# Will this change to a Trainium2 kernel pass its check?

The kernel runs 3 model parts in a row (w2v, aftf, olmo1) on the 8 cores of one Trainium2 chip. It is written with Tile and Bass and kept as a source tree under src/, which a build step joins into one file. The check builds it, runs it in the instruction-level simulator with the race detector on, and compares the outputs with a reference. The source before the change passes.

## The change

~~~diff
--- a/src/aftf/mlp.py
+++ b/src/aftf/mlp.py
@@ -10,10 +10,11 @@
     def up(self, i):
         nc, ps = self.env.nc, self.ups()
         for k in range(KT):
-            nc.tensor.matmul(ps[:], self.weights.up.view[:, k, i * P : (i + 1) * P], self.h[:, :, k, :], start=k == 0, stop=k == KT - 1)
+            last = nc.tensor.matmul(ps[:], self.weights.up.view[:, k, i * P : (i + 1) * P], self.h[:, :, k, :], start=k == 0, stop=k == KT - 1)
         nc.scalar.activation(self.hid[:, i, :], ps[:], ACT.Gelu_apprx_tanh, bias=self.b_up[:, i : i + 1])
         if i == HID_TILES - 1:
             self.weights.up.done()
+        return last
     def down(self, m):
         nc, ps = self.env.nc, self.downs()
         for i in range(HID_TILES):
--- a/src/aftf/near.py
+++ b/src/aftf/near.py
@@ -19,7 +19,7 @@
         nc.gpsimd.affine_select(near[:], near[:], pattern=pattern, compare_op=ALU.is_ge, fill=0.0, base=0, channel_multiplier=1)
     def turn(self):
         for r in range(TILES):
-            ps = self.env.arena.bank(4 + r % 2, [P, TILES, P], BF16, "near_turn")
+            ps = self.env.arena.bank(3 + r % 2, [P, TILES, P], BF16, "near_turn")
             for t in range(r, TILES):
                 self.env.nc.tensor.transpose(ps[:, t, :], self.rows[:, t, r * P : (r + 1) * P], self.env.consts.identity[:])
             self.env.nc.vector.tensor_copy(self.turned[:, r, r * P :], ps[:, r:, :].rearrange("p t c -> p (t c)"))
--- a/src/common/stream.py
+++ b/src/common/stream.py
@@ -1,5 +1,7 @@
+from concourse import mybir
 from src.common.arena import SLOTS
 from src.common.base import BF16, P
+WAIT = mybir.DependencyInfo(mybir.DependencyClass.Sync, mybir.DependencyReason.DATA)
 SLOT = 4096
 class Block:
     def __init__(self, stream, srcs):
@@ -11,14 +13,17 @@
         return one
     def done(self):
         self.stream.release(self)
-def fetch(env, sem, tile, transfers, queue=None):
+def fetch(env, sem, tile, transfers, queue=None, behind=None):
     with env.tc.tile_critical(name="fetch", done={(sem, 16 * len(transfers)): [tile]}):
+        if behind is not None:
+            env.tc.add_manual_dep(env.tc.active_crit_inst, behind.ins.name, WAIT, reason="gate of the stream")
         for dst, src in transfers:
             (queue or env.nc.sync).dma_start(dst, src).then_inc(sem, 16)
 class Stream:
     def __init__(self, env, slots):
         self.env, self.slots, self.blocks, self.loaded, self.freed = env, slots, [], 0, 0
         self.sems = [env.tc.alloc_semaphore(f"slot{i}") for i in range(SLOTS)]
+        self.gate, self.paused = None, False
     def plan(self, loads):
         new = [Block(self, src if isinstance(src, list) else [src]) for src in loads]
         self.blocks += new
@@ -31,12 +36,22 @@
                 _, k, n = src.shape
                 block.views.append(slot[:, at : at + k * n].rearrange("p (k n) -> p k n", k=k))
                 at += k * n
-            fetch(self.env, self.sems[self.loaded % SLOTS], slot, list(zip(block.views, block.srcs)))
+            fetch(self.env, self.sems[self.loaded % SLOTS], slot, list(zip(block.views, block.srcs)), behind=self.gate)
             self.loaded += 1
     def release(self, block):
         block.over = True
         while self.freed < len(self.blocks) and self.blocks[self.freed].over:
             self.freed += 1
+        if not self.paused:
+            self.fill(self.freed + SLOTS)
+    def pause(self):
+        self.paused = True
+    def more(self, count, gate):
+        self.gate = gate
+        assert self.loaded + count <= self.freed + SLOTS
+        self.fill(self.loaded + count)
+    def resume(self, gate):
+        self.paused, self.gate = False, gate
         self.fill(self.freed + SLOTS)
 def row_tiles(w):
     return w[:, :].rearrange("(k p) n -> p k n", p=P)
--- a/src/olmo1/glu.py
+++ b/src/olmo1/glu.py
@@ -10,7 +10,7 @@
         for side in range(2):
             ps, w = banks[side](), blocks[i // 2 * 2 + side].view
             for k in range(KT2):
-                nc.tensor.matmul(ps[:], w[:, k, c], h[:, k, :], start=k == 0, stop=k == KT2 - 1)
+                last = nc.tensor.matmul(ps[:], w[:, k, c], h[:, k, :], start=k == 0, stop=k == KT2 - 1)
             sides.append(ps)
         silu = silus()
         nc.scalar.activation(silu[:], sides[0][:], ACT.Silu)
@@ -18,7 +18,7 @@
         if i % 2:
             blocks[i - 1].done()
             blocks[i].done()
-        between.get(i, lambda: None)()
+        between.get(i, lambda last: None)(last)
     return out
 def down_product(env, blocks, hid, part, t):
     nc = env.nc
--- a/src/schedule.py
+++ b/src/schedule.py
@@ -58,11 +58,11 @@
         env.cols.load(env, env.hold, 7, "rest", aftf_config.VECTORS + olmo1_config.VECTORS, env.nc.gpsimd)
         held["near"] = Near(env, side)
         held["rows"] = own.load_rows(env, side)
-    attend(env, more_loads, lambda: held["near"].exponentials(), w2v, lands.mix)
+    attend(env, more_loads, w2v, lands.mix)
     env.cols.turn(env, "w2v")
     env.cols.turn(env, "rest")
     near = held["near"]
-    near.turn()
+    near.exponentials()
     tail = arena.space("work")
     z = tail.tile([P, KT, OWN], F32, "w2v_z")
     h2 = tail.tile([P, KT, OWN], BF16, "w2v_h2")
@@ -83,6 +83,7 @@
     mlp(range(0, FULL), every, wide_hids, (0, 1, 2), True).run()
     own.add_bias(env, z)
     mlp(range(FULL, 8), NEXT, hids[NEXT.stop], (0, 1, 2), False).run()
+    env.stream.pause()
     rest = mlp(range(FULL, 8), REST, hids[REST.stop], (0, 1), True)
     output.add_up(env, acc, z, y, NEXT)
     x, a = y[:, :, NEXT], tail.over()
@@ -93,7 +94,9 @@
     norm.mean()
     norm.variance(load, then=tables.GELU)
     aftf_own.gather_norm(env, norm, h, lands.h1)
-    rest.step(10)
+    rest.step(4)
+    near.turn()
+    rest.step(6)
     f = Features(env, a.over(), aftf, lands.h1, near.turned)
     f.keys()
     f.values()
@@ -114,7 +117,8 @@
     flat = "p k t -> p (k t)"
     env.links.gather([(lands.h2[:].rearrange("p r k t -> p r (k t)"), o.h[:].rearrange(flat))], "R p f -> S p R f")
     m = SharedMlp(env, o.space.over(), aftf, lands.h2, env.cols["aftf_b_mup"])
-    for i in range(aftf_config.HID_TILES):
+    env.stream.more(5, m.up(0))
+    for i in range(1, aftf_config.HID_TILES):
         m.up(i)
     for i in range(KT):
         m.down(i)
@@ -133,7 +137,7 @@
     def load_residual():
         held["res"] = finish.residual(env, space, lands.y1)
         env.nc.sync.dma_start(env.outs[1][:, :], lands.y1)
-    hid = glu.hidden(env, space, olmo1.glu, h, {0: send_y1, 1: send_y0, 4: load_residual})
+    hid = glu.hidden(env, space, olmo1.glu, h, {0: lambda _: send_y1(), 1: lambda _: send_y0(), 2: env.stream.resume, 4: lambda _: load_residual()})
     env.links.store(held["sent"], [(env.outs[0][:, :], lands.y0)])
     return space, hid, held["res"]
 def last_part(env, weights, lands, state):
--- a/src/w2v/attend.py
+++ b/src/w2v/attend.py
@@ -1,12 +1,13 @@
 from src.common import tables
 from src.common.base import BF16, CORES, P
+from src.common.warm import warm
 from src.w2v.config import OWN
 from src.w2v.entry import Entry
 from src.w2v.maxima import Maxima
 from src.w2v.mixing import Mixing
 from src.w2v.qkv import Heads, Projection
 PROJECT = [
-    *(("T", 2), ("Q", 0, 0), ("K", 0, 0), ("V", 0, 0), ("T", 3), ("T", 4), ("T", 5), ("Q", 0, 1), ("K", 0, 1), ("V", 0, 1)),
+    *(("Q", 0, 0), ("K", 0, 0), ("V", 0, 0), ("T", 2), ("T", 3), ("T", 4), ("T", 5), ("Q", 0, 1), ("K", 0, 1), ("V", 0, 1)),
     *(("T", 6), ("M", 2), ("T", 7), ("M", 2), ("Q", 1, 0), ("M", 2), ("K", 1, 0), ("M", 2), ("V", 1, 0), ("M", 1), ("T", 8), ("M", 1)),
     *(("R", 0, 0), ("T", 9), ("M", 2), ("M", 2), ("Q", 1, 1), ("M", 2), ("K", 1, 1), ("M", 2), ("M", 2), ("V", 1, 1)),
 ]
@@ -20,10 +21,11 @@
     *(("E", 1, 0, 3), ("E", 1, 0, 4), ("E", 1, 1, 0), ("S", 1, 0), ("E", 1, 1, 1), ("F", 1, 0), ("S", 1, 1), ("E", 1, 1, 2), ("F", 1, 1)),
     *(("E", 1, 1, 3), ("E", 1, 1, 4), ("S", 1, 2), ("S", 1, 3), ("F", 1, 2), ("S", 1, 4), ("F", 1, 3), ("F", 1, 4)),
 ]
-def attend(env, more_loads, between, weights, own):
+def attend(env, more_loads, weights, own):
     tables.switch(env, tables.LOGEXP)
     work, ring = env.arena.space("work"), env.arena.space("ring", skip=env.arena.base_of_slot(8))
     entry = Entry(env, ring)
+    warm(env, 7, 4.5)
     entry.load(0, 2)
     env.stream.fill(1)
     entry.load(2, 5)
@@ -63,7 +65,6 @@
     for name in MIX_FIRST:
         step(name)
     mixing.more_banks()
-    between()
     for name in MIX_SECOND:
         step(name)
     env.links.scatter([(own[:], mix[:])], "R p S a -> S p R a")
~~~

## Review

The diff moves near.exponentials and near.turn, pauses the weight stream and gates its loads in src/schedule.py. What order of steps, spaces and bank users does src/schedule.py set around those hunks?

~~~text
$ cat -n src/schedule.py | sed -n '36,115p'
36	        env.stream = Stream(env, env.arena.space("ring").turns(SLOTS, [P, SLOT], BF16, "slot"))
37	        plan = env.stream.plan
38	        weights = (
39	            w2v_loads.Weights(plan(w2v_loads.loads(ins))),
40	            aftf_loads.Weights(plan(aftf_loads.loads(ins))),
41	            olmo1_loads.Weights(plan(olmo1_loads.loads(ins))),
42	        )
43	        lands = FirstLands(env)
44	        with session(env, lands, 3):
45	            state = first_part(env, weights, lands)
46	        lands = SecondLands(env)
47	        with session(env, lands, 5):
48	            state = second_part(env, weights, lands, state)
49	        lands = LastLands(env)
50	        with session(env, lands, 4):
51	            last_part(env, weights[2], lands, state)
52	def first_part(env, weights, lands):
53	    arena, (w2v, aftf, _) = env.arena, weights
54	    side = arena.space("lands", skip=12 * 1024)
55	    held = {}
56	    def more_loads():
57	        env.cols.load(env, env.hold, 6, "w2v", w2v_config.VECTORS, env.nc.gpsimd)
58	        env.cols.load(env, env.hold, 7, "rest", aftf_config.VECTORS + olmo1_config.VECTORS, env.nc.gpsimd)
59	        held["near"] = Near(env, side)
60	        held["rows"] = own.load_rows(env, side)
61	    attend(env, more_loads, lambda: held["near"].exponentials(), w2v, lands.mix)
62	    env.cols.turn(env, "w2v")
63	    env.cols.turn(env, "rest")
64	    near = held["near"]
65	    near.turn()
66	    tail = arena.space("work")
67	    z = tail.tile([P, KT, OWN], F32, "w2v_z")
68	    h2 = tail.tile([P, KT, OWN], BF16, "w2v_h2")
69	    y = env.hold.tile([P, KT, OWN], BF16, "y0")
70	    every = slice(0, OWN)
71	    hids = {c.stop: tail.turns(4, [P, c.stop - c.start], BF16, f"w2v_hid{c.start}_{c.stop}") for c in (NEXT, REST)}
72	    scratch = tail.over()
73	    zb = scratch.tile([P, KT, OWN], BF16, "w2v_zb")
74	    res = own.residual(env, scratch, *held["rows"])
75	    warm(env, 4, 1.5)
76	    own.out_project(env, w2v.w_o, lands.mix, res, z, zb)
77	    wide_hids = scratch.turns(4, [P, OWN], BF16, "w2v_hid")
78	    own.norm(env, scratch, z, zb, h2)
79	    acc = Accumulators(env, (5, 6, 7), OWN, "w2v_acc")
80	    def mlp(js, cols, hid, banks, release):
81	        ups = arena.banks(banks, [P, cols.stop - cols.start], F32, "w2v_up_ps")
82	        return Pass(env, w2v.mlp, h2[:, :, cols], env.cols["w2v_b_up"], acc, ups, hid, js, cols, release)
83	    mlp(range(0, FULL), every, wide_hids, (0, 1, 2), True).run()
84	    own.add_bias(env, z)
85	    mlp(range(FULL, 8), NEXT, hids[NEXT.stop], (0, 1, 2), False).run()
86	    rest = mlp(range(FULL, 8), REST, hids[REST.stop], (0, 1), True)
87	    output.add_up(env, acc, z, y, NEXT)
88	    x, a = y[:, :, NEXT], tail.over()
89	    load = tables.switch(env, tables.LOGEXP)
90	    norm = aftf_own.first_norm(env, a, x)
91	    h = a.tile([P, KT, 64], BF16, "aftf_h")
92	    mix = a.tile([P, aftf_config.TOKENS], BF16, "aftf_mix")
93	    norm.mean()
94	    norm.variance(load, then=tables.GELU)
95	    aftf_own.gather_norm(env, norm, h, lands.h1)
96	    rest.step(10)
97	    f = Features(env, a.over(), aftf, lands.h1, near.turned)
98	    f.keys()
99	    f.values()
100	    f.gates()
101	    rest.step(2)
102	    f.turns()
103	    rest.step(2)
104	    f.mix(mix[:])
105	    env.links.scatter([(lands.mix1[:], mix[:])], "R p (S a) -> S p R a")
106	    rest.run()
107	    output.add_up(env, acc, z, y, REST)
108	    o = aftf_own.Own(env, a.over(), x, aftf.w_o, lands.mix1)
109	    o.project()
110	    return o, y
111	def second_part(env, weights, lands, state):
112	    (_, aftf, olmo1), (o, y) = weights, state
113	    o.second_norm()
114	    flat = "p k t -> p (k t)"
115	    env.links.gather([(lands.h2[:].rearrange("p r k t -> p r (k t)"), o.h[:].rearrange(flat))], "R p f -> S p R f")
~~~

Lines 54, 59, 64-65 and 97 of src/schedule.py place Near in the lands space at skip 12 * 1024 and hand near.turned to Features; the diff moves turn between rest.step(4) and rest.step(6). Where do near.rows and near.turned lie, and which tiles do exponentials and turn touch?

~~~text
$ cat -n src/aftf/near.py | sed -n '1,30p'
1	from src.common.base import ACT, ALU, AX, BF16, F32, P
2	from src.common.stream import fetch
3	from src.aftf.config import TILES, TOKENS
4	class Near:
5	    def __init__(self, env, space):
6	        self.env = env
7	        self.pos = space.tile([P, TILES, TOKENS], BF16, "pos")
8	        self.rows = space.tile([P, TILES, TOKENS], BF16, "near_rows")
9	        self.top = space.tile([P, TILES], F32, "pos_top")
10	        self.turned = env.hold.tile([P, TILES, TOKENS], BF16, "near_t")
11	        src = env.ins["aftf_pos"][:, :].rearrange("(t p) r -> p t r", p=P)
12	        fetch(env, env.tc.alloc_semaphore("pos"), self.pos, [(self.pos[:], src)], env.nc.gpsimd)
13	    def exponentials(self):
14	        nc, near = self.env.nc, self.rows
15	        nc.vector.tensor_reduce(self.top[:], self.pos[:], axis=AX.X, op=ALU.max, negate=True)
16	        for t in range(TILES):
17	            nc.scalar.activation(near[:, t, :], self.pos[:, t, :], ACT.Exp, bias=self.top[:, t : t + 1])
18	        pattern = [[P, TILES], [-1, TOKENS]]
19	        nc.gpsimd.affine_select(near[:], near[:], pattern=pattern, compare_op=ALU.is_ge, fill=0.0, base=0, channel_multiplier=1)
20	    def turn(self):
21	        for r in range(TILES):
22	            ps = self.env.arena.bank(4 + r % 2, [P, TILES, P], BF16, "near_turn")
23	            for t in range(r, TILES):
24	                self.env.nc.tensor.transpose(ps[:, t, :], self.rows[:, t, r * P : (r + 1) * P], self.env.consts.identity[:])
25	            self.env.nc.vector.tensor_copy(self.turned[:, r, r * P :], ps[:, r:, :].rearrange("p t c -> p (t c)"))
~~~

The diff puts near_turn on banks 3 and 4, while line 79 of src/schedule.py gives banks 5 to 7 to the accumulators. Which code in src/ asks for PSUM banks or arena spaces, and with which numbers and skips?

~~~text
$ grep -rnE '\.banks?\(|\.space\(|Accumulators\(|warm\(|def (over|turns|tile|base_of_slot)|FirstLands|SLOTS' src
src/olmo1/finish.py:14:    ps = env.arena.bank(4 + t, [P, OUT], F32, "share_ps")
src/olmo1/glu.py:7:    banks = [arena.banks((2 * side, 2 * side + 1), [P, TOKENS], F32, f"glu_ps{side}") for side in range(2)]
src/olmo1/glu.py:26:        ps = env.arena.bank(4 * (1 - t % 2) + c, [P, BANK], F32, "down_ps")
src/main.py:5:def tile_stack_w2v_aftf_olmo1_kernel(tc, ins, outs):
src/schedule.py:9:from src.common.arena import SLOTS, Arena
src/schedule.py:15:from src.common.lands import FirstLands, LastLands, SecondLands
src/schedule.py:33:        env.hold = env.arena.space("hold")
src/schedule.py:36:        env.stream = Stream(env, env.arena.space("ring").turns(SLOTS, [P, SLOT], BF16, "slot"))
src/schedule.py:43:        lands = FirstLands(env)
src/schedule.py:54:    side = arena.space("lands", skip=12 * 1024)
src/schedule.py:66:    tail = arena.space("work")
src/schedule.py:75:    warm(env, 4, 1.5)
src/schedule.py:79:    acc = Accumulators(env, (5, 6, 7), OWN, "w2v_acc")
src/schedule.py:81:        ups = arena.banks(banks, [P, cols.stop - cols.start], F32, "w2v_up_ps")
src/schedule.py:124:    space = env.arena.space("work")
src/common/norm.py:30:        self.stat = lambda what: env.arena.bank(bank, [P, self.n], F32, f"{name}_{what}")
src/common/norm.py:44:            warm()
src/common/warm.py:2:def warm(env, bank, us):
src/common/warm.py:5:    ps = env.arena.bank(bank, [P, BANK], F32, "warm_ps")
src/common/arena.py:5:SLOTS = 16
src/common/arena.py:6:ZONES = dict(hold=11 * KIB, lands=24 * KIB + 512, work=44 * KIB, ring=SLOTS * SLOT_BYTES)
src/common/arena.py:20:    def base_of_slot(n):
src/common/arena.py:30:        return Turns(lambda i: self.bank(numbers[i % len(numbers)], shape, dtype, name))
src/common/arena.py:45:    def tile(self, shape, dtype, name):
src/common/arena.py:47:    def turns(self, n, shape, dtype, name):
src/common/arena.py:50:    def over(self):
src/common/stream.py:1:from src.common.arena import SLOTS
src/common/stream.py:21:        self.sems = [env.tc.alloc_semaphore(f"slot{i}") for i in range(SLOTS)]
src/common/stream.py:34:            fetch(self.env, self.sems[self.loaded % SLOTS], slot, list(zip(block.views, block.srcs)))
src/common/stream.py:40:        self.fill(self.freed + SLOTS)
src/common/lands.py:2:class FirstLands:
src/common/lands.py:4:        space = env.arena.space("lands")
src/common/lands.py:12:        nc, space = env.nc, env.arena.space("lands")
src/common/lands.py:22:        space = env.arena.space("lands")
src/common/project.py:6:        self.held = [env.arena.bank(b, [P, self.per, n], F32, f"{name}{i}") for i, b in enumerate(numbers)]
src/common/rows.py:4:    ps = env.arena.bank(bank, [tokens, KT, P], BF16, f"{name}_ps")
src/common/rows.py:11:    ps = env.arena.bank(bank, [P, KT, tokens], BF16, f"{name}_ps")
src/common/columns.py:21:        ps = env.arena.bank(bank, [P, total], BF16, f"turn_{group}")
src/aftf/near.py:22:            ps = self.env.arena.bank(4 + r % 2, [P, TILES, P], BF16, "near_turn")
src/aftf/mlp.py:8:        self.ups = env.arena.banks((2, 3), [P, TOKENS], F32, "aftf_up_ps")
(63 lines in all)
~~~

near.py lines 7 to 10 put pos, near_rows and pos_top in the side space and near_t in hold, and the grep put the placing code in src/common/arena.py. How are offsets, reuse and bank turnover decided there?

~~~text
$ cat -n src/common/arena.py | sed -n '1,80p'
1	from math import prod
2	from concourse import mybir
3	from src.common.base import KIB
4	SLOT_BYTES = 8 * KIB
5	SLOTS = 16
6	ZONES = dict(hold=11 * KIB, lands=24 * KIB + 512, work=44 * KIB, ring=SLOTS * SLOT_BYTES)
7	LIMIT = 207 * KIB + 768
8	ALIGN = 32
9	BANK_BYTES = 2 * KIB
10	class Arena:
11	    def __init__(self, stack, tc):
12	        assert sum(ZONES.values()) <= LIMIT, sum(ZONES.values())
13	        self.sbuf = stack.enter_context(tc.sbuf_pool(name="arena", bufs=1))
14	        self.psum = stack.enter_context(tc.psum_pool(name="banks", bufs=1))
15	        self.base, at = {}, 0
16	        for name, size in ZONES.items():
17	            self.base[name] = at
18	            at += size
19	    @staticmethod
20	    def base_of_slot(n):
21	        return n * SLOT_BYTES
22	    def space(self, zone, skip=0, size=None):
23	        end = self.base[zone] + (ZONES[zone] if size is None else skip + size)
24	        assert end <= self.base[zone] + ZONES[zone]
25	        return Space(self, zone, self.base[zone] + skip, end)
26	    def bank(self, number, shape, dtype, name):
27	        assert number * BANK_BYTES + prod(shape[1:]) * mybir.dt.size(dtype) <= 8 * BANK_BYTES
28	        return self.psum.tile(shape, dtype, name=name, offset=number * BANK_BYTES)
29	    def banks(self, numbers, shape, dtype, name):
30	        return Turns(lambda i: self.bank(numbers[i % len(numbers)], shape, dtype, name))
31	class Turns:
32	    def __init__(self, make):
33	        self.make, self.count = make, 0
34	    def __call__(self):
35	        self.count += 1
36	        return self.make(self.count - 1)
37	class Space:
38	    def __init__(self, arena, zone, at, end):
39	        self.arena, self.zone, self.at, self.end = arena, zone, at, end
40	    def _take(self, shape, dtype):
41	        at, size = self.at, prod(shape[1:]) * mybir.dt.size(dtype)
42	        self.at += -(-size // ALIGN) * ALIGN
43	        assert self.at <= self.end, f"{self.zone}: {self.at - self.end} bytes too many"
44	        return at
45	    def tile(self, shape, dtype, name):
46	        return self.arena.sbuf.tile(shape, dtype, name=name, offset=self._take(shape, dtype))
47	    def turns(self, n, shape, dtype, name):
48	        places = [self._take(shape, dtype) for _ in range(n)]
49	        return Turns(lambda i: self.arena.sbuf.tile(shape, dtype, name=name, offset=places[i % n]))
50	    def over(self):
51	        return Space(self.arena, self.zone, self.at, self.end)
~~~

The bank grep on src/ named Accumulators(env, (5, 6, 7)) and the held banks in src/common/project.py line 6. Which callers fix bank numbers by a Projection, norm, rows or turn call, and which classes hold banks across steps?

~~~text
$ grep -rnE 'numbers|Held|Product|Accumulator|bank|Norm\(|rows\.|\.tile\(\[|\.turns\(|\.over\(' src/aftf
src/aftf/near.py:7:        self.pos = space.tile([P, TILES, TOKENS], BF16, "pos")
src/aftf/near.py:8:        self.rows = space.tile([P, TILES, TOKENS], BF16, "near_rows")
src/aftf/near.py:9:        self.top = space.tile([P, TILES], F32, "pos_top")
src/aftf/near.py:10:        self.turned = env.hold.tile([P, TILES, TOKENS], BF16, "near_t")
src/aftf/near.py:22:            ps = self.env.arena.bank(4 + r % 2, [P, TILES, P], BF16, "near_turn")
src/aftf/mlp.py:6:        self.hid = space.tile([P, HID_TILES, TOKENS], BF16, "aftf_hid")
src/aftf/mlp.py:7:        self.part = space.tile([P, CORES, KT, OWN], BF16, "aftf_part")
src/aftf/mlp.py:8:        self.ups = env.arena.banks((2, 3), [P, TOKENS], F32, "aftf_up_ps")
src/aftf/mlp.py:9:        self.downs = env.arena.banks((4, 2, 3), [P, TOKENS], F32, "aftf_down_ps")
src/aftf/mlp.py:30:        nc, ps = self.env.nc, self.env.arena.bank(4, [P, KT, OWN], F32, "aftf_sum_ps")
src/aftf/own.py:4:from src.common.project import Accumulators, project
src/aftf/own.py:7:    return FeatureNorm(env, space, 3, x, x, EPS, "aftf_fn", env.cols["aftf_g_a"], env.cols["aftf_b_a"])
src/aftf/own.py:20:        self.norm = FeatureNorm(env, space, 4, self.z[:], self.zb, EPS, "aftf_fn2", cols["aftf_g_m"], cols["aftf_b_m"])
src/aftf/own.py:23:        acc = Accumulators(self.env, (3,), OWN, "aftf_o_ps")
src/aftf/features.py:9:        self.rows = {n: space.tile([P, TILES, P], BF16, f"{n}_rows") for n in ("num", "den")}
src/aftf/features.py:10:        self.columns = {n: space.tile([P, 1], F32, n) for n in ("k_top", "k_shift", "half_bq")}
src/aftf/features.py:11:    def _project(self, j, bank):
src/aftf/features.py:12:        ps = self.env.arena.bank(bank, [P, TOKENS], F32, f"aftf_proj{j}")
src/aftf/features.py:32:    def _turn(self, x, name, bank):
src/aftf/features.py:33:        ps = self.env.arena.bank(bank, [P, TILES, P], BF16, f"{name}_turn")
src/aftf/features.py:41:    def _sum(self, name, bank):
src/aftf/features.py:42:        acc = self.env.arena.bank(bank, [P, TOKENS], F32, f"{name}_ps")
~~~

The bank grep showed line 6 of src/common/project.py taking several banks into self.held. When does that class take them and when does it write and close each one?

~~~text
$ cat -n src/common/project.py | sed -n '1,50p'
1	from src.common.base import BANK, F32, KT, P
2	class Accumulators:
3	    def __init__(self, env, numbers, n, name):
4	        self.n, self.per = n, BANK // n
5	        assert len(numbers) * self.per >= KT
6	        self.held = [env.arena.bank(b, [P, self.per, n], F32, f"{name}{i}") for i, b in enumerate(numbers)]
7	    def __getitem__(self, m):
8	        return self.held[m // self.per][:, m % self.per, :]
9	    def opens_bank(self, m):
10	        return m % self.per == 0
11	    def drain(self, fn):
12	        for i, bank in enumerate(self.held):
13	            m = slice(i * self.per, min((i + 1) * self.per, KT))
14	            if m.start < KT:
15	                fn(bank[:, : m.stop - m.start, :], m)
16	def project(env, acc, weights, act):
17	    for m in range(KT):
18	        for k in range(KT):
19	            env.nc.tensor.matmul(acc[m], weights(k)[:, m * P : (m + 1) * P], act(k), start=k == 0, stop=k == KT - 1)
~~~

project.py lines 4 to 6 ask for banks 5, 6 and 7 at schedule.py line 79 and line 107 drains them last, so near_turn on 3 and 4 stays off them. The diff also puts warm on bank 7 and delays T 2 in src/w2v/attend.py: how do its steps map to banks and tiles?

~~~text
$ cat -n src/w2v/attend.py | sed -n '8,75p'
8	PROJECT = [
9	    *(("T", 2), ("Q", 0, 0), ("K", 0, 0), ("V", 0, 0), ("T", 3), ("T", 4), ("T", 5), ("Q", 0, 1), ("K", 0, 1), ("V", 0, 1)),
10	    *(("T", 6), ("M", 2), ("T", 7), ("M", 2), ("Q", 1, 0), ("M", 2), ("K", 1, 0), ("M", 2), ("V", 1, 0), ("M", 1), ("T", 8), ("M", 1)),
11	    *(("R", 0, 0), ("T", 9), ("M", 2), ("M", 2), ("Q", 1, 1), ("M", 2), ("K", 1, 1), ("M", 2), ("M", 2), ("V", 1, 1)),
12	]
13	MIX_FIRST = [
14	    *(("E", 0, 0, 0), ("R", 0, 1), ("E", 0, 0, 1), ("M", 2), ("E", 0, 0, 2), ("M", 2), ("E", 0, 0, 3), ("M", 2), ("E", 0, 0, 4), ("M", 2)),
15	    *(("E", 0, 1, 0), ("M", 2), ("S", 0, 0), ("E", 0, 1, 1), ("M", 2), ("F", 0, 0), ("S", 0, 1), ("R", 1, 0)),
16	    *(("E", 0, 1, 2), ("M", 2), ("F", 0, 1), ("E", 0, 1, 3), ("M", 2), ("E", 0, 1, 4), ("M", 2), ("M", 2), ("S", 0, 2)),
17	]
18	MIX_SECOND = [
19	    *(("E", 1, 0, 0), ("F", 0, 2), ("S", 0, 3), ("E", 1, 0, 1), ("R", 1, 1), ("F", 0, 3), ("S", 0, 4), ("E", 1, 0, 2), ("F", 0, 4)),
20	    *(("E", 1, 0, 3), ("E", 1, 0, 4), ("E", 1, 1, 0), ("S", 1, 0), ("E", 1, 1, 1), ("F", 1, 0), ("S", 1, 1), ("E", 1, 1, 2), ("F", 1, 1)),
21	    *(("E", 1, 1, 3), ("E", 1, 1, 4), ("S", 1, 2), ("S", 1, 3), ("F", 1, 2), ("S", 1, 4), ("F", 1, 3), ("F", 1, 4)),
22	]
23	def attend(env, more_loads, between, weights, own):
24	    tables.switch(env, tables.LOGEXP)
25	    work, ring = env.arena.space("work"), env.arena.space("ring", skip=env.arena.base_of_slot(8))
26	    entry = Entry(env, ring)
27	    entry.load(0, 2)
28	    env.stream.fill(1)
29	    entry.load(2, 5)
30	    env.stream.fill(8)
31	    heads = Heads(env, work)
32	    proj = Projection(env, ring, weights.qkv, entry.h, heads)
33	    proj.load()
34	    entry.statistics(0)
35	    entry.turn(0)
36	    entry.turn(1)
37	    proj.fold()
38	    entry.statistics(1)
39	    entry.statistics(2)
40	    more_loads()
41	    mix = work.tile([P, CORES, OWN], BF16, "mix")
42	    maxima = Maxima(env, work, heads)
43	    mixing = Mixing(env, work, heads, proj.bias[:, 2:3], mix)
44	    def step(*names):
45	        for name in names:
46	            kind, *at = name
47	            steps[kind](*at)
48	    steps = {
49	        "T": entry.turn,
50	        "Q": lambda s, c: proj.queries_or_keys(0, s, c),
51	        "K": lambda s, c: proj.queries_or_keys(1, s, c),
52	        "V": proj.values,
53	        "M": maxima.step,
54	        "R": maxima.rows,
55	        "E": mixing.exponentials,
56	        "S": mixing.sums,
57	        "F": mixing.turn,
58	    }
59	    for name in PROJECT:
60	        step(name)
61	    weights.qkv.done()
62	    env.stream.fill(16)
63	    for name in MIX_FIRST:
64	        step(name)
65	    mixing.more_banks()
66	    between()
67	    for name in MIX_SECOND:
68	        step(name)
69	    env.links.scatter([(own[:], mix[:])], "R p S a -> S p R a")
~~~

The arena lines place tiles by fixed offsets inside each zone, and the diff pauses the weight stream and later adds 5 blocks. What do the load lists of w2v, aftf and olmo1 in src/ plan, block by block, and where is each block released?

~~~text
$ grep -rnE 'def loads|row_tiles|done\(\)|blocks|Loads|\.release|^(FULL|NEXT|REST)|^(HID|HID_TILES|TILES|TOKENS|OWN|KT|KT2|HEADS|BANK|SHARE)[A-Z_0-9, ]* =' src
src/olmo1/config.py:2:TOKENS = 256
src/olmo1/config.py:5:KT2 = WIDTH // P
src/olmo1/config.py:6:HID = 1024
src/olmo1/config.py:7:HID_TILES = HID // P
src/olmo1/config.py:8:OWN = 64
src/olmo1/glu.py:3:def hidden(env, space, blocks, h, between):
src/olmo1/glu.py:11:            ps, w = banks[side](), blocks[i // 2 * 2 + side].view
src/olmo1/glu.py:19:            blocks[i - 1].done()
src/olmo1/glu.py:20:            blocks[i].done()
src/olmo1/glu.py:23:def down_product(env, blocks, hid, part, t):
src/olmo1/glu.py:28:            w = blocks[i // 2].view[:, i % 2, c * BANK : (c + 1) * BANK]
src/olmo1/loads.py:2:from src.common.stream import row_tiles
src/olmo1/loads.py:5:def loads(ins):
src/olmo1/loads.py:6:    gate, up, down = (row_tiles(ins[f"olmo1_w_{n}"]) for n in ("gate", "up", "down"))
src/olmo1/loads.py:13:    def __init__(self, blocks):
src/olmo1/loads.py:15:        self.glu, self.down = blocks[:n], blocks[n:]
src/common/base.py:6:KT = D // P
src/common/base.py:15:BANK = 512
src/common/arena.py:9:BANK_BYTES = 2 * KIB
src/common/stream.py:13:        self.stream.release(self)
src/common/stream.py:20:        self.env, self.slots, self.blocks, self.loaded, self.freed = env, slots, [], 0, 0
src/common/stream.py:24:        self.blocks += new
src/common/stream.py:27:        while self.loaded < min(upto, len(self.blocks)):
src/common/stream.py:28:            block = self.blocks[self.loaded]
src/common/stream.py:38:        while self.freed < len(self.blocks) and self.blocks[self.freed].over:
src/common/stream.py:41:def row_tiles(w):
src/common/mlp.py:2:from src.common.stream import row_tiles
src/common/mlp.py:3:HID = 4096
src/common/mlp.py:5:TILES = BLOCK // P
src/common/mlp.py:6:HID_TILES = HID // P
src/common/mlp.py:8:    up, down, loads = row_tiles(w_up), row_tiles(w_down), []
src/common/mlp.py:15:    def __init__(self, env, blocks, h, b_up, acc, ups, hids, js=range(HID // BLOCK), cols=slice(None), release=True):
src/common/mlp.py:16:        self.env, self.blocks, self.h, self.b_up, self.acc, self.cols = env, blocks, h, b_up, acc, cols
src/common/mlp.py:17:        self.ups, self.hids, self.release, self.at, self.open = ups, hids, release, 0, {}
src/common/mlp.py:33:        w = self.blocks[2 * j].view
src/common/mlp.py:40:        w = self.blocks[2 * j + 1].view
src/common/mlp.py:45:        if self.release and i == TILES - 1:
src/common/mlp.py:46:            self.blocks[2 * j].done()
src/common/mlp.py:47:            self.blocks[2 * j + 1].done()
src/aftf/config.py:2:TOKENS = 512
(68 lines in all)
~~~

attend.py lines 35-36 run entry.turn 0 and 1 and line 9 runs T 2 before Q 0 0, an order that the diff reverses; the grep did not show every load list. Which token columns does each projection chunk read in src/w2v, and which tiles and banks do entry.turn and Projection use?

~~~text
$ grep -rnE 'def |CHUNK|chunk|TOKENS|self\.h\b|\.h\[|bank\(|banks\(|hT|slice\(|SPAN|SEQ' src/w2v/qkv.py
3:from src.w2v.config import CHUNKS, E, HEADS, SEG_TILES, TILES, TOKENS
5:    def __init__(self, env, space):
7:        self.q = space.tile([P, HEADS, TOKENS], BF16, "q_heads")
8:        self.k = space.tile([P, HEADS, TOKENS], BF16, "k_heads")
17:    def own(h):
18:        return slice(E * h, E * h + E)
20:    def other(h):
21:        return slice(E * (1 - h), E * (1 - h) + E)
23:    def __init__(self, env, space, block, h, heads):
24:        self.env, self.h, self.heads, self.block = env, h, heads, block
27:        self.ps = env.arena.banks((2, 3), [P, BANK], F32, "qk_ps")
28:        self.vps = env.arena.banks((4,), [P, BANK // P, P], F32, "v_ps")
29:    def load(self):
38:    def fold(self):
41:        turned = env.arena.bank(5, [P, 4], BF16, "bias_turn")
44:        ps = env.arena.bank(5, [P, 3], F32, "bias_ps")
52:    def queries_or_keys(self, j, s, c):
54:        first, last = (s * SEG_TILES + t for t in CHUNKS[c])
57:            nc.tensor.matmul(ps[:, :n], self.w[j][:, k, :], self.h[:, k, at : at + n], start=k == 0, stop=k == KT - 1)
61:    def values(self, s, c):
63:        first, last = (s * SEG_TILES + t for t in CHUNKS[c])
66:                nc.tensor.matmul(ps[:, t - first, :], self.h[:, k, t * P : (t + 1) * P], self.w[2][:, k, :], start=k == 0, stop=k == KT - 1)
~~~

qkv.py lines 54-57 show that Q s c reads columns of tiles first to last, taken from CHUNKS[c] offset by s times SEG_TILES, so T 2 matters by CHUNKS[0]. Does that range include tile 2, and what does entry.turn write?

~~~text
$ grep -rnE 'CHUNKS|SEG_TILES|TILES =|def turn|def load\(|self\.h =|self\.h\[|bank\(|banks\(|TOKENS =|[^_]OWN =|def statistics|for .* in (range|loads)' src/w2v
src/w2v/mixing.py:2:from src.w2v.config import CHUNKS, E, HEADS, SCALE, SEG, SEG_TILES, SEGS, TAIL
src/w2v/mixing.py:6:        self.ex = [[space.tile([P, SEG_TILES, HEADS, (b - a) * P], BF16, f"exp{s}{c}") for c, (a, b) in enumerate(CHUNKS)] for s in range(SEGS)]
src/w2v/mixing.py:9:        self.ps = env.arena.banks((0, 2), [P, HEADS, BANK], F32, "exp_ps")
src/w2v/mixing.py:10:        self.sum = env.arena.banks((4,), [P, HEADS, E + 1], F32, "mix_ps")
src/w2v/mixing.py:11:        self.turn_ps = env.arena.banks((5,), [P, P], BF16, "mix_turn")
src/w2v/mixing.py:15:        a, b = (s * SEG + t * P for t in CHUNKS[c])
src/w2v/mixing.py:17:        for h in range(HEADS):
src/w2v/mixing.py:20:    def more_banks(self):
src/w2v/mixing.py:21:        self.sum = self.env.arena.banks((4, 6), [P, HEADS, E + 1], F32, "mix_ps")
src/w2v/mixing.py:22:        self.turn_ps = self.env.arena.banks((5, 7), [P, P], BF16, "mix_turn")
src/w2v/mixing.py:25:        c = next(c for c, (a, b) in enumerate(CHUNKS) if a <= i < b)
src/w2v/mixing.py:26:        at, ps = (i - CHUNKS[c][0]) * P, self.sum()
src/w2v/mixing.py:27:        for h in range(HEADS):
src/w2v/mixing.py:28:            for j in range(SEG_TILES):
src/w2v/mixing.py:29:                v = self.heads.v[:, s * SEG_TILES + j, h, :]
src/w2v/mixing.py:30:                nc.tensor.matmul(ps[:, h, :], self.ex[s][c][:, j, h, at : at + P], v, start=j == 0, stop=j == SEG_TILES - 1)
src/w2v/mixing.py:35:    def turn(self, s, i):
src/w2v/mixing.py:38:        t = s * SEG_TILES + i
src/w2v/config.py:2:TOKENS = 1280
src/w2v/config.py:3:TILES = TOKENS // P
src/w2v/config.py:6:SEG_TILES = SEG // P
src/w2v/config.py:11:CHUNKS = ((0, 2), (2, 5))
src/w2v/maxima.py:2:from src.w2v.config import CHUNKS, HALF, HEADS, SEG, SEG_TILES, SEGS
src/w2v/maxima.py:6:        self.part = [space.tile([P, SEG_TILES, HEADS, 2], F32, f"max_part{s}") for s in range(SEGS)]
src/w2v/maxima.py:7:        self.minus = [space.tile([P, SEG_TILES, P], BF16, f"max_minus{s}") for s in range(SEGS)]
src/w2v/maxima.py:8:        self.ps = env.arena.banks((6, 7), [P, HALF], F32, "max_ps")
src/w2v/maxima.py:11:        self.units = [(s, i, h, c) for s in range(SEGS) for i in range(SEG_TILES) for h in range(HEADS) for c in range(2)]
src/w2v/maxima.py:20:        nc, (first, last) = self.env.nc, CHUNKS[c]
src/w2v/maxima.py:23:        ps = self.env.arena.bank(5, [P, last - first, P], BF16, "max_turn")
src/w2v/maxima.py:24:        for i in range(first, last):
src/w2v/maxima.py:27:        for h in range(HEADS):
src/w2v/attend.py:65:    mixing.more_banks()
src/w2v/qkv.py:3:from src.w2v.config import CHUNKS, E, HEADS, SEG_TILES, TILES, TOKENS
src/w2v/qkv.py:10:        for h in range(HEADS):
src/w2v/qkv.py:25:        self.w = [space.tile([P, KT, P], BF16, f"qkv_gained{j}") for j in range(3)]
src/w2v/qkv.py:27:        self.ps = env.arena.banks((2, 3), [P, BANK], F32, "qk_ps")
src/w2v/qkv.py:28:        self.vps = env.arena.banks((4,), [P, BANK // P, P], F32, "v_ps")
src/w2v/qkv.py:29:    def load(self):
src/w2v/qkv.py:41:        turned = env.arena.bank(5, [P, 4], BF16, "bias_turn")
src/w2v/qkv.py:44:        ps = env.arena.bank(5, [P, 3], F32, "bias_ps")
(57 lines in all)
~~~

config.py line 11 gives CHUNKS[0] as (0, 2), so Q 0 0 reads tiles 0 and 1, turned at attend.py lines 35-36; the delayed T 2 is closed. Still open: near_rows against FirstLands tiles, and the pause. How large are h1, mix and mix1, what is FULL, how many blocks does each plan list, and what are consts?

~~~text
$ grep -rnE 'FULL,? .*=|FULL =|loads \+=|loads\.append|return \[|return loads|self\.(h1|h2|mix|mix1|y0|y1) ?=|self\.(qkv|w_o|mlp|up|down|glu).*= .*blocks|row_tiles\(|consts ?=|^D =|^P =|^BLOCK|^(REST|NEXT)|^(OWN|SEG) =|in range\(.*us' src
src/olmo1/config.py:8:OWN = 64
src/olmo1/loads.py:6:    gate, up, down = (row_tiles(ins[f"olmo1_w_{n}"]) for n in ("gate", "up", "down"))
src/olmo1/loads.py:15:        self.glu, self.down = blocks[:n], blocks[n:]
src/common/norm.py:20:        return [(mv[:, i, 0:1], rstd[:, i : i + 1]) for i in range(self.pair)]
src/common/warm.py:6:    for _ in range(round(us / 0.265)):
src/common/base.py:3:P = 128
src/common/base.py:5:D = 1024
src/common/stream.py:41:def row_tiles(w):
src/common/mlp.py:4:BLOCK = 512
src/common/mlp.py:8:    up, down, loads = row_tiles(w_up), row_tiles(w_down), []
src/common/mlp.py:10:        loads.append(up[:, :, j * BLOCK : (j + 1) * BLOCK])
src/common/mlp.py:11:        loads.append(down[:, j * TILES : (j + 1) * TILES, :])
src/common/mlp.py:12:    return loads
src/common/lands.py:5:        self.mix = space.tile([P, CORES, 160], BF16, "land_mix")
src/common/lands.py:6:        self.h1 = space.tile([P, CORES, KT, 64], BF16, "land_h1")
src/common/lands.py:7:        self.mix1 = space.tile([P, CORES, 64], BF16, "land_mix1")
src/common/lands.py:9:        return [self.mix[:], self.h1[:], self.mix1[:]]
src/common/lands.py:13:        self.h2 = space.tile([P, CORES, KT, 64], BF16, "land_h2")
src/common/lands.py:16:        self.y0 = nc.dram_tensor("land_y0", [1280, D], BF16)[:, :]
src/common/lands.py:17:        self.y1 = nc.dram_tensor("land_y1", [512, D], BF16)[:, :]
src/common/lands.py:19:        return [self.h2[:], self.share[:], self.unit[:], self.y0, self.y1]
src/common/lands.py:26:        return [t[:] for t in (*self.share, *self.y2)]
src/aftf/config.py:4:OWN = 64
src/aftf/loads.py:3:    qkv = [row_tiles(ins[f"aftf_w_{n}"]) for n in "kvq"]
src/aftf/loads.py:4:    w_o = row_tiles(ins["aftf_w_o"])
src/aftf/loads.py:5:    return [qkv, w_o[:, 0:4, :], w_o[:, 4:8, :], row_tiles(ins["aftf_w_mup"]), row_tiles(ins["aftf_w_mdown"])]
src/aftf/loads.py:8:        self.kvq, self.w_o, self.up, self.down = blocks[0], blocks[1:3], blocks[3], blocks[4]
src/build.py:152:        return [x.decode() for x in lines]
src/w2v/mixing.py:5:        self.env, self.heads, self.bias, self.mix = env, heads, bias, mix
src/w2v/config.py:4:SEG = 640
src/w2v/config.py:14:OWN = TAIL + EVEN + ODD
src/w2v/config.py:15:REST = slice(0, TAIL + EVEN)
src/w2v/config.py:16:NEXT = slice(TAIL + EVEN, OWN)
src/w2v/config.py:18:FULL = 4
src/w2v/loads.py:5:    w_o = row_tiles(ins["w2v_w_o"])
src/w2v/loads.py:6:    return [qkv, w_o[:, 0:4, :], w_o[:, 4:8, :], *mlp_loads(ins["w2v_w_up"], ins["w2v_w_down"])]
src/w2v/loads.py:9:        self.qkv, self.w_o, self.mlp = blocks[0], blocks[1:3], blocks[3:]
~~~

FULL is 4: 1+2+8 = 11 blocks freed and 11+16 = 27 loaded at the pause; lands take 2560+8192+1024 = 11776 bytes, below 12288, so near_rows is clear. Open are the gate and the warm operand. How does lib/concourse define add_manual_dep and active_crit_inst, and does a dependency inside a critical section hold?

~~~text
$ grep -rnE 'add_manual_dep|active_crit_inst|class DependencyInfo|class DependencyClass|class DependencyReason' lib/concourse
(library or docs, not printed)
~~~

The grep was not printed, so how a dependency inside a critical section is lowered stays open, as does the operand of warm. Do the closed hazards and the weighed open ones bear out in the check?

## Verdict

1. near_turn on banks 3 and 4: project.py:6 asks for banks 5, 6 and 7 at schedule.py:79, and they drain at line 107. The moved turn lies between these lines, so bank 5 would likely block; 3 and 4 are free of the accumulators and of the ups of rest (0, 1). The norm of own.py:7 uses bank 3, and its use precedes rest.step(4).
2. near_rows lives longer. lands.py:5-7 take 2560 + 8192 + 1024 = 11776 bytes, below the skip of 12288 at schedule.py:54; near_t lies in hold. The gather of h1 cannot touch near_rows.
3. Delayed T 2: CHUNKS[0] is (0, 2), so Q, K and V 0 0 read tiles 0 and 1, turned at attend.py:35-36.
4. Pause: FULL = 4 gives 1 + 2 + 8 = 11 freed and 27 loaded. The w2v plan has 19 blocks and the aftf plan 5, so blocks 0 to 23 are loaded. more(5) reaches 32; by then 19 + 3 = 22 are freed, likely, and 32 <= 38 holds. Glu i = 2 uses blocks 26 and 27, both loaded, and resume fills the rest.
5. Gates: each gated load stands behind a matmul emitted earlier, which does not need that load. No cycle appears. The lowering of add_manual_dep inside a critical section was not read: open, weighed as likely sound.
6. The operand of warm on bank 7 at the start was not read: open, likely a constant. Bank 7 is next asked for by maxima.py:8.
The risk that weighs most, the bank of near_turn, comes out safe.

Forecast: passes.

## The check

~~~text
tile_stack_w2v_aftf_olmo1.py: 37 modules, 1214 lines
Relative error of output 0 in the simulator: 3.455e-03
Relative error of output 1 in the simulator: 4.605e-03
Relative error of output 2 in the simulator: 5.628e-03
1 passed
~~~

## What the pass rests on

The changed kernel passed, with relative errors of 3.455e-03, 4.605e-03 and 5.628e-03. The choice that weighs most is banks 3 and 4 for near_turn, because the accumulators of project.py line 6, asked for at schedule.py line 79, hold bank 5 until the drain for REST. Does the former pair, 4 and 5, at the new place stop the build?

The moved near.turn runs between rest.step(4) and rest.step(6), while the tiles w2v_acc0 to w2v_acc2 of Accumulators hold banks 5, 6 and 7. Banks 3 and 4 keep the transposes off them. With 4 + r % 2 the second near_turn tile asks for bank 5, whose holder is still to be written by the later steps of rest and read by output.add_up for REST. These stand behind the transposes in program order, so the slot request and the release should wait on each other.

~~~diff
--- a/src/aftf/near.py
+++ b/src/aftf/near.py
@@ -19,7 +19,7 @@
         nc.gpsimd.affine_select(near[:], near[:], pattern=pattern, compare_op=ALU.is_ge, fill=0.0, base=0, channel_multiplier=1)
     def turn(self):
         for r in range(TILES):
-            ps = self.env.arena.bank(3 + r % 2, [P, TILES, P], BF16, "near_turn")
+            ps = self.env.arena.bank(4 + r % 2, [P, TILES, P], BF16, "near_turn")
             for t in range(r, TILES):
                 self.env.nc.tensor.transpose(ps[:, t, :], self.rows[:, t, r * P : (r + 1) * P], self.env.consts.identity[:])
             self.env.nc.vector.tensor_copy(self.turned[:, r, r * P :], ps[:, r:, :].rearrange("p t c -> p (t c)"))
~~~

deadlock: Tile's scheduler refuses the kernel at the build, with near_turn waiting for the tile slot at bank 5 that w2v_acc0 holds until the last add_up, which stands behind it.

~~~text
tile_stack_w2v_aftf_olmo1.py: 37 modules, 1214 lines
E   concourse.bass_interp.DeadlockException: Deadlock detected!
E   Tile near_turn_2073 (needed by I-2074, InstMatmult from src/aftf/near.py:24) is waiting for a slot of tag 'offset=10240 bytes=2048 bufs=1 align_bytes=32' of pool 'banks' (bufs=1); all of that tag's slots are held by w2v_acc0_1304.
E   If the tiles on a line above must be live at the same time, raise bufs= for their tag or give some of them another tag.
E   If tiles on the same bytes must be live at the same time, give one of them other bytes, for example with offset= or a larger ring window.
Core 0 deadlocked waiting for tile slot near_turn_2073 (space=PSUM, bytes=262144, tag=Some("offset=10240 bytes=2048 bufs=1 align_bytes=32_banks_98")) in I-2074
(cores stuck: [0]; every core's waits and its program are in check.log)
1 failed
~~~

## Why

In src/schedule.py the change moves near.turn between rest.step(4) and rest.step(6). There the Accumulators tiles still hold PSUM banks 5, 6 and 7, asked for at line 79 and drained for REST by output.add_up, behind the transposes in program order. src/aftf/near.py now puts near_turn on banks 3 and 4, and this version passed. With 4 + r % 2 restored at the new place, Tile's scheduler stopped at the build: near_turn waited for the slot at offset 10240, bank 5, held by w2v_acc0. The runs do not isolate the stream gate, the pause, warm on bank 7 or the delayed T 2. In these runs, near_turn on banks 4 and 5 held when turned before the accumulators were taken and failed between their taking and their last drain, where banks 3 and 4 held.

Read before the verdict: src/schedule.py:36-115, src/aftf/near.py:1-30, src/common/arena.py:1-80, src/common/project.py:1-50, src/w2v/attend.py:8-75.
